# Will this change to a Trainium2 kernel pass its check?

The kernel runs 3 model parts in a row (nomic, lumina, bloom560) on the 8 cores of one Trainium2 chip. It is written with Tile and Bass and kept as a source tree under src/, which a build step joins into one file. The check builds it, runs it in the instruction-level simulator with the race detector on, and compares the outputs with a reference. The source before the change passes.

## The change

~~~diff
--- a/src/bloom/attend.py
+++ b/src/bloom/attend.py
@@ -26,22 +26,31 @@
     k.stream.release(wv, done)
     yield
     k.t["b_vn"] = k.free[1] = act.do([done], nc.scalar.copy, k.at("b_vn")[:], acc)
-def softmax(k, scored):
-    nc, pe, dve, act = k.nc, k.pe, k.dve, k.act
-    s, sn = k.bank(2)[0:32, :], k.bank(0)[0:32, 0:1]
+def scores(k, scored):
+    nc, pe, dve = k.nc, k.pe, k.dve
+    turned, sn = k.bank(2)[:, 0:128].rearrange("p (j b h) -> p j b h", j=4, h=2), k.bank(0)[0:32, 0:1]
     pe.wait(k.t["b_q"], k.free[2], k.free[0])
     for b in range(16):
-        lhsT = k.at("b_qbd")[:, 32 * b : 32 * b + 32]
-        nc.tensor.matmul(s, lhsT, k.at("b_kT")[:, b, :, :], start=b == 0, stop=b == 15)
-        inst = nc.tensor.matmul(sn, lhsT, k.at("b_kn")[:, b : b + 1], start=b == 0, stop=b == 15)
-        if b in (5, 10):
+        for j in range(4):
+            nc.tensor.matmul(turned[:, j, b, :], k.at("b_kT")[:, b, j, :], k.at("b_qbd")[:, 34 * b : 34 * b + 2], start=True, stop=True)
+        inst = nc.tensor.matmul(sn, k.at("b_qbd")[:, 32 * b : 32 * b + 32], k.at("b_kn")[:, b : b + 1], start=b == 0, stop=b == 15)
+        if b == 7:
             yield
     done = pe.tick(inst)
     scored(done)
     yield
+    copied = dve.do([done], nc.vector.tensor_copy, k.at("b_sT")[:], k.bank(2)[:, 0:128])
+    yield
+    pe.wait(copied, k.t["b_ident"])
+    for j in range(4):
+        inst = nc.tensor.transpose(k.bank(2)[0:32, 128 * j : 128 * j + 128], k.at("b_sT")[:, 32 * j : 32 * j + 32], k.at("b_ident")[:])
+    k.t["b_s"] = pe.tick(inst)
+    yield
+def softmax(k):
+    nc, dve, act = k.nc, k.dve, k.act
     sc, pn = k.at("b_sc"), k.at("b_pn")
-    dve.do([done, k.t["b_bias"]], nc.vector.scalar_tensor_tensor, sc[:, 0:512], s, 0.125, k.at("b_bias")[:], MUL, ADD)
-    k.free[2] = k.free[0] = done = dve.do([], nc.vector.tensor_scalar, sc[:, 512:513], sn, 0.125, None, MUL)
+    dve.do([k.t["b_s"], k.t["b_bias"]], nc.vector.scalar_tensor_tensor, sc[:, 0:512], k.bank(2)[0:32, :], 0.125, k.at("b_bias")[:], MUL, ADD)
+    k.free[2] = k.free[0] = done = dve.do([], nc.vector.tensor_scalar, sc[:, 512:513], k.bank(0)[0:32, 0:1], 0.125, None, MUL)
     yield
     done = dve.do([done], nc.vector.tensor_reduce, k.at("b_negm")[:], sc[:], X, MAX, negate=True)
     done = act.do([done], nc.scalar.activation, sc[:], sc[:], EXP, bias=k.at("b_negm")[:], accum_out=k.at("b_sum")[:])
@@ -82,6 +91,7 @@
     yield
     yield from norm(k, k.at("b_x"), k.at("b_x"), ready, "g_a", "b_a")
     yield from project(k)
-    yield from softmax(k, scored)
+    yield from scores(k, scored)
+    yield from softmax(k)
     yield from mix(k)
 
--- a/src/bloom/plan.py
+++ b/src/bloom/plan.py
@@ -7,9 +7,9 @@
 def work(at):
     f = (128, KB, 16)
     return pack(
-        at, ("b_bias", (32, 512), F32), ("b_qbd", (128, 512), BF), ("b_sel", (2, 32), BF), ("b_slope", (2, 1), BF), ("b_neg", (32, 1), F32), ("b_bv", (1, 128), BF),
+        at, ("b_bias", (32, 512), F32), ("b_qbd", (128, 512), BF), ("b_ident", (128, 128), F32), ("b_sel", (2, 32), BF), ("b_slope", (2, 1), BF), ("b_neg", (32, 1), F32), ("b_bv", (1, 128), BF),
         ("b_part0", f, BF), ("b_x16", f, BF), ("b_x", f, BF), ("b_c", f, F32), ("b_sq", f, BF), ("b_ln", (128, 16), F32), ("b_r", (128, 16), F32), ("b_t", f, F32),
-        ("b_hT", f, BF), ("b_hT2", (128, KB, 16, 2), BF), ("b_kn", (128, 16), BF), ("b_vn", (32, 128), BF), ("b_sc", (32, 513), F32),
+        ("b_hT", f, BF), ("b_hT2", (128, KB, 16, 2), BF), ("b_kn", (128, 16), BF), ("b_vn", (32, 128), BF), ("b_sT", (128, 128), F32), ("b_sc", (32, 513), F32),
         ("b_pn", (32, 513), BF), ("b_negm", (32, 1), F32), ("b_sum", (32, 1), F32), ("b_rec", (32, 1), F32), ("b_last", (32, 1), F32), ("b_diag", (32, 32), BF),
         ("b_pT", (128, 4, 32), BF), ("b_half", (128, 16), F32), ("b_mix", (128, 16), BF), ("b_x1", f, F32), ("b_xb", f, BF),
         ("b_pre", (128, 4, 16), F32), ("b_cube", (128, 4, 16), F32), ("b_tanh", (128, 4, 16), F32), ("b_hid", (128, 4, 16), BF), ("b_part", (128, 128), BF),
--- a/src/bloom/setup.py
+++ b/src/bloom/setup.py
@@ -9,6 +9,7 @@
     nc, pool, bias = k.nc, k.pool, k.at("b_bias")
     k.t["b_dist"] = pool.do([pool.now], nc.gpsimd.iota, bias[:].rearrange("p (j n) -> p j n", j=4), [[-1, 4], [-4, 128]], base=S, channel_multiplier=0, allow_small_or_imprecise_dtypes=True)
     k.t["b_zero"] = pool.do([pool.now], nc.gpsimd.memset, k.at("b_qbd")[:], 0.0)
+    k.t["b_ident"] = pool.do([pool.now], nc.gpsimd.tensor_copy, k.at("b_ident")[:], k.ident)
 def run(k, bank):
     nc, pe, dve = k.nc, k.pe, k.dve
     bias, sel, neg = k.at("b_bias"), k.at("b_sel"), k.at("b_neg")
~~~

## Review

The diff adds tiles b_ident and b_sT, a new step scores in src/bloom/attend.py, and a copy of k.ident in src/bloom/setup.py. Where in src/bloom/plan.py does work(at) begin, and what is its byte limit?

~~~text
$ cat -n src/bloom/plan.py | sed -n '1,60p'
1	from src.bloom.config import KB
2	from src.common.arena import pack
3	from src.common.names import BF, F32
4	from src.common.stream import matrix
5	def persist(values, keys):
6	    return {**pack(values, ("b_vv", (128, 16, 2, 4, 64), BF)), **pack(keys, ("b_kT", (128, 16, 4, 128), BF))}
7	def work(at):
8	    f = (128, KB, 16)
9	    return pack(
10	        at, ("b_bias", (32, 512), F32), ("b_qbd", (128, 512), BF), ("b_sel", (2, 32), BF), ("b_slope", (2, 1), BF), ("b_neg", (32, 1), F32), ("b_bv", (1, 128), BF),
11	        ("b_part0", f, BF), ("b_x16", f, BF), ("b_x", f, BF), ("b_c", f, F32), ("b_sq", f, BF), ("b_ln", (128, 16), F32), ("b_r", (128, 16), F32), ("b_t", f, F32),
12	        ("b_hT", f, BF), ("b_hT2", (128, KB, 16, 2), BF), ("b_kn", (128, 16), BF), ("b_vn", (32, 128), BF), ("b_sc", (32, 513), F32),
13	        ("b_pn", (32, 513), BF), ("b_negm", (32, 1), F32), ("b_sum", (32, 1), F32), ("b_rec", (32, 1), F32), ("b_last", (32, 1), F32), ("b_diag", (32, 32), BF),
14	        ("b_pT", (128, 4, 32), BF), ("b_half", (128, 16), F32), ("b_mix", (128, 16), BF), ("b_x1", f, F32), ("b_xb", f, BF),
15	        ("b_pre", (128, 4, 16), F32), ("b_cube", (128, 4, 16), F32), ("b_tanh", (128, 4, 16), F32), ("b_hid", (128, 4, 16), BF), ("b_part", (128, 128), BF),
16	        ("b_total", f, F32), ("b_yT", f, BF), ("b_y2", (16, 1024), BF),
17	    )
18	def loads_keys(ins):
19	    keys = ins["bloom560_k_past"]
20	    return [("b_k", (128, 8, 256), [((0, 0), keys[b : b + 4].rearrange("b h (p j) e -> p (b h) (j e)", j=4))]) for b in range(0, 16, 4)]
21	def loads(ins):
22	    i = lambda n: ins["bloom560_" + n]
23	    qk = ("b_qk", (128, 8, 256), [(0, i("w_q")), (128, i("w_k"))])
24	    return [qk, ("b_v", (128, 8, 128), [(0, i("w_v"))])] + matrix("b_o", i("w_o"), 8, 256) + matrix("b_up", i("w_up"), 8, 256) + matrix("b_down", i("w_down"), 4, 512)
~~~

Lines 7-17 of src/bloom/plan.py show one packed range that begins at the argument at, with no limit in that file; the new tiles push the later ones up. Which lines of src/ call work( or persist( and pack, and which name k.ident, b_ident, b_qbd or a tile's limit?

~~~text
$ grep -rnE 'work\(|persist\(|pack\(|\bident\b|b_ident|b_qbd|LIMIT|limit' src
src/bloom/first.py:12:        inst = nc.tensor.matmul(total, k.ident, k.at("b_px")[:, r, :], start=r == 0, stop=r == 7)
src/bloom/final.py:8:        inst = nc.tensor.matmul(ps, k.ident, k.at("b_parts")[:, r, :], start=r == 0, stop=r == 7)
src/bloom/final.py:14:        inst = nc.tensor.transpose(ps[:, b * 128 : b * 128 + 128], k.at("b_yT")[:, b, :], k.ident)
src/bloom/setup.py:11:    k.t["b_zero"] = pool.do([pool.now], nc.gpsimd.memset, k.at("b_qbd")[:], 0.0)
src/bloom/setup.py:15:    picked = dve.do([k.t["const"]], nc.vector.tensor_copy, sel[:].rearrange("p (b h) -> p b h", b=16), k.ident[0:2, 0:2].unsqueeze(1).to_broadcast([2, 16, 2]))
src/bloom/plan.py:5:def persist(values, keys):
src/bloom/plan.py:6:    return {**pack(values, ("b_vv", (128, 16, 2, 4, 64), BF)), **pack(keys, ("b_kT", (128, 16, 4, 128), BF))}
src/bloom/plan.py:7:def work(at):
src/bloom/plan.py:9:    return pack(
src/bloom/plan.py:10:        at, ("b_bias", (32, 512), F32), ("b_qbd", (128, 512), BF), ("b_sel", (2, 32), BF), ("b_slope", (2, 1), BF), ("b_neg", (32, 1), F32), ("b_bv", (1, 128), BF),
src/bloom/cache.py:17:                inst = nc.tensor.matmul(ps[64 * h : 64 * h + 64, j, :], unit[:, b % 4 * 2 + h, 64 * j : 64 * j + 64], k.ident, start=True, stop=True)
src/bloom/attend.py:18:        dve.do([done, k.t["b_zero"]], nc.vector.tensor_scalar, k.at("b_qbd")[rows, h::34], q[rows, :], k.vec("bloom560_b_q")[rows, :], None, ADD)
src/bloom/attend.py:34:        lhsT = k.at("b_qbd")[:, 32 * b : 32 * b + 32]
src/bloom/attend.py:59:        inst = nc.tensor.transpose(tp[:, j, :], pn[:, 128 * j : 128 * j + 128], k.ident[0:32, 0:32])
src/bloom/attend.py:62:    diag = dve.do([last], nc.vector.tensor_scalar, k.at("b_diag")[:], k.ident[0:32, 0:32], k.at("b_last")[:], None, MUL)
src/common/arena.py:11:def pack(at, *rows):
src/common/core.py:20:    def ident(self):
src/common/core.py:21:        return self.at("ident")[:]
src/common/attn.py:38:            done = pe.tick(self.nc.tensor.matmul(self.bank(bank)[64:65, (t - t0) * 128 : (t - t0) * 128 + 128], self.b["negm"][i % 2][:, t - t0 : t - t0 + 1], self.k.ident, start=True, stop=True))
src/common/consts.py:15:    ident = k.at("ident")[:]
src/common/consts.py:16:    zero = pool.tick(nc.gpsimd.memset(ident, 0.0))
src/common/consts.py:21:    k.t["const"] = pool.tick(nc.gpsimd.affine_select(out=ident, in_=ident, compare_op=mybir.AluOpType.not_equal, fill=1.0, base=0, pattern=[[-1, 128]], channel_multiplier=1))
src/common/consts.py:33:    dve.wait(pe.tick(nc.tensor.transpose(ps, k.at("rows")[0:ROWS, :], k.ident[0:ROWS, 0:ROWS])))
src/common/plan.py:10:    const = pack(0, ("ident", (128, 128), BF), ("ones", (128, 128), BF), ("rows", (128, 128), BF), ("table", (128, 128), F32), ("eps", (128, 3), F32))
src/common/plan.py:11:    kept = lumina.persist(end(const))
src/common/plan.py:14:    over = pack(end(kept), ("l_sum0", received[0], BF), ("l_sum4", received[4], BF), ("l_rows0", (PARTS[0][1], 1536), BF))
src/common/plan.py:15:    recv1 = pack(end(folded), ("l_zsA", (128, 8, 384), BF), ("l_zsB", (128, 8, 384), BF), ("n_recv", (96, 8, 160), BF))
src/common/plan.py:16:    recv2 = pack(
src/common/plan.py:20:    heads = pack(
src/common/plan.py:24:    ring = pack(SLAB - SLOTS * 4096, *((f"ring{i}", (128, 2048), BF) for i in range(SLOTS)))
src/common/plan.py:26:    first = nomic.work(end(heads))
src/common/plan.py:28:    second = lumina.work(heads["qT"].at, end(heads))
src/common/plan.py:29:    low = bloom.persist(second["l_pT1"].end, ring[f"ring{TURNED.start}"].at)
src/common/plan.py:30:    third = bloom.work(low["b_vv"].end)
src/common/plan.py:31:    sum1 = pack(end(low), ("l_sum1", received[1], BF))
src/common/plan.py:32:    h = pack(ring[f"ring{KEPT.stop}"].at, ("l_recvA", (128, 8, 128), BF), ("l_recvB", (128, 8, 64), BF), *((f"l_h2_{q}", shape, BF) for q, shape in received.items()))
src/common/heads.py:16:            inst = nc.tensor.transpose(ps[:, h, :], rot[:, 2 * h : 2 * h + 2, :].rearrange("p n e -> p (n e)"), k.ident)
src/common/heads.py:19:        nc.tensor.transpose(ps[:, 0, :], rot[:, 0:2, :].rearrange("p n e -> p (n e)"), k.ident)
src/common/heads.py:20:        inst = nc.tensor.transpose(ps[0:64, 1, :], rot[:, 2, :], k.ident)
src/nomic/output.py:11:            inst = nc.tensor.transpose(ps[:, i, :], y0T[:, i, 80 * h : 80 * h + 80], k.ident)
(66 lines in all)
~~~

The grep puts the allocation in src/common/plan.py, where line 30 starts bloom.work at the end of b_vv; it also prints the BF ident at line 10 and shows no named limit. Which other groups overlap that range, and which assertions or offsets decide how far the shifted work tiles may reach?

~~~text
$ cat -n src/common/plan.py | sed -n '1,65p'
1	from src.bloom import plan as bloom
2	from src.common.arena import SLAB, Buffer, end, pack
3	from src.common.names import BF, F32
4	from src.lumina import plan as lumina
5	from src.lumina.config import KB, PARTS
6	from src.nomic import plan as nomic
7	SLOTS, KEPT, ONCE, TURNED = 28, range(10, 21), range(4), range(4, 8)
8	BEHIND_OPROJ, BEHIND_SCORES, BEHIND_H2 = range(28, 29), range(29, 33), range(33, 34)
9	def whole():
10	    const = pack(0, ("ident", (128, 128), BF), ("ones", (128, 128), BF), ("rows", (128, 128), BF), ("table", (128, 128), F32), ("eps", (128, 3), F32))
11	    kept = lumina.persist(end(const))
12	    folded = lumina.folded(end(kept))
13	    received = {q: (128, 8, KB * n) for q, (_, n) in enumerate(PARTS)}
14	    over = pack(end(kept), ("l_sum0", received[0], BF), ("l_sum4", received[4], BF), ("l_rows0", (PARTS[0][1], 1536), BF))
15	    recv1 = pack(end(folded), ("l_zsA", (128, 8, 384), BF), ("l_zsB", (128, 8, 384), BF), ("n_recv", (96, 8, 160), BF))
16	    recv2 = pack(
17	        end(folded), *((n, (128, 8, 128), BF) for n in ("b_x16s", "b_px", "b_parts")), ("b_every", (128, 8, 16), BF), ("l_mixA", (128, 8, 128), BF), ("l_mixB", (128, 8, 64), BF),
18	        *((f"l_rows{q}", (PARTS[q][1], 1536), BF) for q in (2, 3)),
19	    )
20	    heads = pack(
21	        max(end(recv1), end(recv2)), ("qT", (128, 3, 1024), BF), ("kT", (128, 3, 1280), BF), ("v", (128, 10, 3, 65), BF),
22	        *((f"{n}{i}", s, t) for i in range(2) for n, s, t in (("part", (128, 4, 3), F32), ("negm", (128, 4), BF), ("recip", (128, 4), F32))),
23	    )
24	    ring = pack(SLAB - SLOTS * 4096, *((f"ring{i}", (128, 2048), BF) for i in range(SLOTS)))
25	    down = lumina.sums(ring["ring0"].at)
26	    first = nomic.work(end(heads))
27	    tabs = lumina.tables(end(first))
28	    second = lumina.work(heads["qT"].at, end(heads))
29	    low = bloom.persist(second["l_pT1"].end, ring[f"ring{TURNED.start}"].at)
30	    third = bloom.work(low["b_vv"].end)
31	    sum1 = pack(end(low), ("l_sum1", received[1], BF))
32	    h = pack(ring[f"ring{KEPT.stop}"].at, ("l_recvA", (128, 8, 128), BF), ("l_recvB", (128, 8, 64), BF), *((f"l_h2_{q}", shape, BF) for q, shape in received.items()))
33	    late_slots = {
34	        f"ring{i}": Buffer(at + 4096 * j, [128, 2048], BF)
35	        for at, slots in ((down["l_part1"].end, BEHIND_OPROJ), (low["b_kT"].at, BEHIND_SCORES), (h["l_h2_2"].at, BEHIND_H2))
36	        for j, i in enumerate(slots)
37	    }
38	    assert late_slots["ring28"].end == ring[f"ring{ONCE.stop - 1}"].end and end(second) <= low["b_vv"].end and end(third) <= ring["ring0"].at
39	    assert low["b_kT"].end == ring[f"ring{TURNED.stop - 1}"].end == late_slots["ring32"].end
40	    n_w = {"n_w": Buffer(folded["l_w"].at, [128, 3, 6, 192], BF)}
41	    rows = {f"l_rows{q}": Buffer({**over, **recv2}[n].at, [PARTS[q][1], 1536], BF) for q, n in ((1, "l_mixA"), (4, "l_rows0"))}
42	    late = {f"l_sum{q}": Buffer(h[n].at, list(received[q]), BF) for q, n in ((2, "l_h2_1"), (3, "l_recvA"))}
43	    assert late["l_sum3"].end <= h["l_h2_1"].at and late["l_sum2"].end <= h["l_h2_2"].at
44	    assert end(over) <= end(folded) and end(tabs) <= ring["ring0"].at and end(h) <= SLAB
45	    assert end(sum1) <= ring[f"ring{KEPT.start}"].at, f"{end(sum1)} past slot {KEPT.start} at {ring[f'ring{KEPT.start}'].at}"
46	    parts = [const, kept, folded, over, recv1, recv2, heads, first, tabs, second, down, low, third, sum1, ring, h, late, late_slots, n_w, rows]
47	    out = {name: b for part in parts for name, b in part.items()}
48	    assert sum(map(len, parts)) == len(out), "two buffers of one name"
49	    return out
50	def loads(ins):
51	    n_o, n_ffn = nomic.loads(ins)
52	    l_qkv, l_o, l_ffn = lumina.loads(ins)
53	    return lumina.loads_mod(ins) + n_o + n_ffn[:18] + l_qkv + n_ffn[18:] + bloom.loads_keys(ins), l_o + l_ffn + bloom.loads(ins), "b_k"
~~~

Lines 26-30 and 44 answer this: nomic.work and lumina.tables lie below ring0, as does bloom.work (line 38 asserts end(third)), so live ranges may overlap. How large are the nomic tiles that precede, by the shapes in src/nomic/plan.py?

~~~text
$ grep -rnE 'def (work|tables|persist|folded|sums|end|pack)\b|^SLAB|^    (at|f|return).*|\("[a-z]\w*", |f"\w*\{|^(KB|PARTS|SPANS|[A-Z]+) *=' src/nomic/plan.py
5:def work(at):
6:    keep = pack(at, ("n_own", (80, 2, 768), BF), ("n_ownT", (128, KB, OWN), BF))
7:    front = pack(
8:        end(keep), ("n_cos", (128, KT, 32), BF), ("n_sin", (128, KT, 2, 32), BF), ("n_sinr", (128, KT, 32), BF), *((f"n_{n}{i}", (128, 6, 64), BF) for i in range(2) for n in ("raw", "rb", "rot")),
9:        ("n_xT", (128, KB, KT * 128), BF), ("n_x0", (128, 5, 768), BF), ("n_x1", (128, 5, 768), BF),
11:    attn = pack(end(keep), ("n_mix", (128, QT, 192), BF), ("n_send", (96, 8, OWN), BF), ("n_pT0", (128, KT, 384), BF), ("n_pT1", (128, KT, 384), BF))
13:        attn["n_pT0"].at, ("n_res", (128, KB, OWN), F32), ("n_ln", (128, OWN), F32), ("n_r", (128, OWN), F32), ("n_y0T", (128, KB, OWN), BF),
14:        ("n_c", (128, KB, OWN), F32), ("n_sq", (128, KB, OWN), BF), ("n_xb", (128, KB, OWN), BF),
15:        ("n_hid", (128, FB, OWN), BF), *((f"n_{n}{i}", (128, 3, OWN), F32) for i in range(2) for n in ("tanh", "silu")),
16:        ("n_y0", (80, 2, 768), BF),
18:    return {**keep, **front, **attn, **tail}
20:    ffn = []
21:    for c in range(3):
22:        for n in ("gate", "up"):
23:            ffn += matrix(f"n_{n}", ins[f"nomic_w_{n}"][:, c * 1024 : c * 1024 + 1024], 2, 1024)
24:    return matrix("n_o", ins["nomic_w_o"], 8, 256, 96), ffn + matrix("n_down", ins["nomic_w_down"], 8, 256)
~~~

Line 29 of src/common/plan.py places the values after l_pT1 from lumina.work, and line 27 places lumina.tables after nomic.work. Which shapes do lumina.work, lumina.persist and lumina.folded in src/lumina/plan.py give, as terms of the offset where bloom.work starts?

~~~text
$ cat -n src/lumina/plan.py | sed -n '1,50p'
1	from src.common.arena import pack
2	from src.common.names import BF, F32
3	from src.common.stream import matrix
4	from src.lumina.config import D, KB, KT, MOST, OWN, PARTS
5	def persist(at):
6	    return pack(
7	        at, ("l_cond", (128, 2, 12), F32), ("l_c12", (128, 12), BF), ("l_own", (128, 9), F32), ("l_mod", (128, 8, 9), F32), ("l_scale", (128, 2, 12), F32),
8	        ("l_shift", (128, 12), BF), ("l_xT", (128, 6, OWN), BF), ("l_ln", (128, OWN), F32), ("l_r", (128, OWN), F32),
9	    )
10	def folded(at):
11	    return pack(at, ("l_w", (128, 6, 576), BF), ("l_wt", (128, 576), F32), ("l_bias", (128, 576), BF), ("l_ones", (128, 128), BF))
12	def tables(at):
13	    return pack(at, ("l_cos", (128, KT, 32), BF), ("l_sin", (128, KT, 32), BF), ("l_gain", (128, 2, 64), BF), ("l_tabs", (128, 2, 2, KT, 64), BF))
14	def work(heads, at):
15	    front = pack(
16	        at, ("l_c6", (128, 6, OWN), F32), ("l_sq6", (128, 6, OWN), BF), ("l_zA", (128, 3, OWN), BF), ("l_zB", (128, 3, OWN), BF),
17	        *((f"l_{n}{i}", s, t) for i in range(2) for n, s, t in (
18	            ("raw", (128, 6, 64), BF), ("ra", (128, 6, 64), BF), ("rb", (128, 6, 64), BF),
19	            ("sqh", (128, 6, 64), BF), ("ss", (128, 6), F32), ("lnh", (128, 6), F32), ("rs", (128, 6), F32))),
20	        *((f"l_rot{i}", (128, 6, 64), BF) for i in range(3)),
21	    )
22	    attn = pack(at, ("l_pT0", (128, KT, 512), BF), ("l_pT1", (128, KT, 512), BF))
23	    tail = pack(
24	        heads, ("l_res", (128, KB, OWN), F32), *((f"l_h{q}", (128, KB, n), BF) for q, (_, n) in enumerate(PARTS)), ("l_c", (128, KB, OWN), F32),
25	        *((f"l_{n}{i}", (128, 256), F32) for i in range(2) for n in ("tanh", "silu")), *((f"l_hid{i}", (128, 4, 256), BF) for i in range(2)),
26	    )
27	    over = {**pack(tail["l_tanh0"].at, ("l_mT", (128, KB, OWN), BF), ("l_sq", (128, KB, OWN), BF)), **pack(tail["l_h0"].at, ("l_xb", (128, KB, OWN), BF))}
28	    assert tail["l_hid1"].end <= attn["l_pT1"].end and tail["l_res"].end <= at
29	    last = pack(tail["l_c"].at, *((f"l_{n}{i}", (128, KB, MOST), t) for n, t in (("y", F32), ("yT", BF)) for i in range(2)))
30	    sums = pack(tail["l_hid1"].end, ("l_s", (128, 4, KB * MOST), F32))
31	    return {**front, **attn, **tail, **over, **last, **sums}
32	def sums(at):
33	    return pack(at, *((f"l_part{i}", (128, 8 * KB * MOST), BF) for i in range(2)))
34	def loads_mod(ins):
35	    w = ins["lumina_w_mod"]
36	    return [("l_wmod", (128, 4, 384), [(0, w[u * 512 : u * 512 + 512, c * 384 : c * 384 + 384])]) for c in range(3) for u in range(3)]
37	def loads(ins):
38	    qkv = []
39	    for u in range(4):
40	        rows = slice(u * 384, u * 384 + 384)
41	        qkv.append(("l_qkv", (128, 3, 576), [(192 * i, ins[f"lumina_w_{n}"][rows, :]) for i, n in enumerate("kqv")]))
42	    ffn = [unit for n in ("gate", "up", "down") for unit in matrix(f"l_{n}", ins[f"lumina_w_{n}"], 4, 512)]
43	    return qkv, loads_o(ins["lumina_w_o"]), ffn
44	def loads_o(w):
45	    out = []
46	    for c in range(0, D, 512):
47	        for u in range(2):
48	            out.append(("l_o", (128, 4, 512), [((0, 0), w[768 * u : 768 * u + 768, c : c + 512].rearrange("(k q) c -> q k c", q=192)[0:128])]))
49	        pairs = w[:, c : c + 512].rearrange("(m two q) c -> two q m c", two=2, q=192)
50	        out.append(("l_o", (128, 4, 512), [((64 * two, 0), pairs[two, 128:192]) for two in range(2)]))
~~~

These two files gave the shapes; bias, b_qbd, b_ident lie past b_vv and likely within nomic.work's tail. Line 44 of src/common/plan.py stays unaffected. In src/schedule.py, which begins the kernel's order, when do the bloom setup steps run against nomic and lumina?

~~~text
$ cat -n src/schedule.py | sed -n '1,80p'
1	from src.bloom import attend as b_attend
2	from src.bloom import cache, final, setup
3	from src.bloom import ffn as b_ffn
4	from src.common import consts, heads
5	from src.common.arena import SLAB
6	from src.common.core import Core
7	from src.common.exchange import Exchange
8	from src.common.names import BF
9	from src.common.plan import BEHIND_H2, BEHIND_OPROJ, BEHIND_SCORES, loads, whole
10	from src.common.section import section
11	from src.common.warm import warm
12	from src.lumina import attend as l_attend
13	from src.lumina import ffn as l_ffn
14	from src.lumina import fold, mod, z
15	from src.lumina import inputs as l_inputs
16	from src.lumina import oproj as l_oproj
17	from src.lumina import qkv as l_qkv
18	from src.lumina.config import PARTS
19	from src.nomic import attend, ffn, inputs, oproj, output, qkv
20	def nomic(k, ex):
21	    with section(k, "nomic_attention"):
22	        inputs.load_weights(k)
23	        inputs.load(k)
24	        consts.fill(k)
25	        consts.load(k)
26	        heads.fill(k)
27	        fold.fill(k)
28	        k.stream.feed()
29	        l_inputs.load(k)
30	        warm(k, 7, 10)
31	        attention = attend.attention(k)
32	        qkv.run(k, lambda: mod.silu(k, 6), lambda: (consts.table(k, 4), attention.start(0, 2)))
33	        attention.run()
34	    ex.send("n_mix", k.at("n_send")[:])
35	    with section(k, "modulation"):
36	        mod.product(k, 5)
37	    ex.send("mod", k.at("l_own")[:])
38	    with section(k, "nomic_tail", k.dve):
39	        k.nc.scalar.preload_act_table_set(k.EXP_LN)
40	        heads.clear_max(k)
41	        l_inputs.tables(k)
42	        warm(k, 7, 6)
43	        oproj.run(k)
44	        ffn.run(k)
45	        z.run(k)
46	    ex.send("zA", k.at("l_zA")[:].rearrange("p b c -> p (b c)"))
47	    with section(k, "nomic_rows"):
48	        fold.split_bias(k)
49	        output.run(k)
50	    ex.send("zB", k.at("l_zB")[:].rearrange("p b c -> p (b c)"))
51	    with section(k, "bloom_keys"):
52	        cache.keys(k, 0)
53	    store_own_y0(k)
54	def lumina(k, ex):
55	    with section(k, "lumina_attention", k.dve):
56	        attention = l_attend.attention(k)
57	        l_qkv.run(k, lambda: k.stream.go("b_qk", k.pe.now), attention)
58	        k.section.finish(k.pool, [k.at(n) for n in ("l_zsA", "l_zsB", "l_w")], k.pe.now)
59	        setup.load(k)
60	        setup.constants(k)
61	        cache.load_values(k)
62	        attention.run()
63	    ex.send_to_first("y0", k.at("n_y0")[:].rearrange("p h c -> p (h c)"), lambda: store_y0(k, ex))
64	    ex.next_group()
65	    ex.send("mixA", k.at("l_mixA")[:])
66	    ex.send("mixB", k.at("l_mixB")[:])
67	    with section(k, "lumina_oproj"):
68	        l_oproj.run(k)
69	    for q in range(len(PARTS)):
70	        with section(k, f"lumina_h{q}"):
71	            l_oproj.part(k, q)
72	        if q < 2:
73	            send_h(k, ex, q)
74	    ex.send("x16", k.at("b_x16")[:].rearrange("p b t -> p (b t)"))
75	    with section(k, "lumina_wait"):
76	        k.nc.scalar.preload_act_table_set(k.EXP_TANH)
77	        k.stream.open(BEHIND_OPROJ, k.pe.now)
78	        warm(k, 4, 24)
79	def send_h(k, ex, q):
80	    ex.send(f"h2_{q}", k.at(f"l_h{q}")[:].rearrange("p b j -> p (b j)"))
~~~

Lines 51-75 of src/schedule.py show setup.load and setup.constants before attention.run, then n_y0 and b_x16 sent. Which config constants and pack rule settle the offsets, and which tiles does setup load?

~~~text
$ grep -rnE '^[A-Z, ]+ = [^j]*$|aligned|\"b_(x16|part0|bv|sel|slope|neg|x)\"|\"n_y0\"|(at|end) = |at \+|def (load|constants|send_to_first|next_group|store_y0|store_own_y0|finish)\b' src
src/bloom/first.py:5:    k.t["b_part0"] = k.dve.do([ready], k.nc.vector.tensor_copy, k.at("b_part0")[:, o : o + n, :], products[:, :, 0, :])
src/bloom/first.py:6:    return k.t["b_part0"]
src/bloom/first.py:16:    return dve.do([done], nc.vector.tensor_tensor, k.at("b_x")[:], k.at("b_t")[:], res, ADD)
src/bloom/config.py:2:SHARDS = {
src/bloom/config.py:16:B, D, FF, S = 16, 1024, 4096, 512
src/bloom/config.py:17:KB = D // 128
src/bloom/config.py:18:EPS = 1e-5
src/bloom/setup.py:4:def load(k):
src/bloom/setup.py:6:    sem.tick(k.nc.sync.dma_start(k.at("b_slope")[:], k.ins["bloom560_slope"][:].unsqueeze(1)))
src/bloom/setup.py:7:    k.t["b_small"] = sem.tick(k.nc.sync.dma_start(k.at("b_bv")[:], k.ins["bloom560_b_v"][:].unsqueeze(0)))
src/bloom/setup.py:8:def constants(k):
src/bloom/setup.py:14:    bias, sel, neg = k.at("b_bias"), k.at("b_sel"), k.at("b_neg")
src/bloom/setup.py:17:    done = pe.do([picked, k.t["b_small"], k.free[bank]], nc.tensor.matmul, ps, sel[:], k.at("b_slope")[:], start=True, stop=True)
src/bloom/plan.py:10:        at, ("b_bias", (32, 512), F32), ("b_qbd", (128, 512), BF), ("b_sel", (2, 32), BF), ("b_slope", (2, 1), BF), ("b_neg", (32, 1), F32), ("b_bv", (1, 128), BF),
src/bloom/plan.py:11:        ("b_part0", f, BF), ("b_x16", f, BF), ("b_x", f, BF), ("b_c", f, F32), ("b_sq", f, BF), ("b_ln", (128, 16), F32), ("b_r", (128, 16), F32), ("b_t", f, F32),
src/bloom/ffn.py:26:    k.free[0] = done = dve.do([done], nc.vector.tensor_tensor, x1[:], y, k.at("b_x")[:], ADD)
src/bloom/cache.py:12:        at = bank + b % 4
src/bloom/attend.py:22:    pe.do([k.free[1], k.t["b_small"], wide], nc.tensor.matmul, acc, k.ones[0:1, 0:32], k.at("b_bv")[:], start=True, stop=False)
src/bloom/attend.py:83:    yield from norm(k, k.at("b_x"), k.at("b_x"), ready, "g_a", "b_a")
src/schedule.py:63:    ex.send_to_first("y0", k.at("n_y0")[:].rearrange("p h c -> p (h c)"), lambda: store_y0(k, ex))
src/schedule.py:74:    ex.send("x16", k.at("b_x16")[:].rearrange("p b t -> p (b t)"))
src/schedule.py:100:        k.section.finish(k.pool, [k.at("b_part0")], k.t["b_part0"])
src/schedule.py:101:    ex.send("b_part0", k.at("b_part0")[:].rearrange("p b t -> p (b t)"))
src/schedule.py:164:def store_own_y0(k):
src/schedule.py:165:    out, y0 = k.outs[0], k.at("n_y0")
src/schedule.py:169:def store_y0(k, ex):
src/common/section.py:13:    def finish(self, lane, tensors, *tickets):
src/common/arena.py:2:SLAB = 212_736
src/common/arena.py:3:BYTES = {BF: 2, F32: 4}
src/common/arena.py:10:        self.end = at + (n + 31) // 32 * 32
src/common/arena.py:15:        at = out[name].end
src/common/stream.py:40:        end = len(self.loads) if self.held is None else self.held
src/common/names.py:2:BF = mybir.dt.bfloat16
src/common/names.py:4:ADD, SUB, MUL, MAX, POW = (getattr(mybir.AluOpType, n) for n in ("add", "subtract", "mult", "max", "pow"))
src/common/names.py:5:X = mybir.AxisListType.X
src/common/names.py:6:EXP, LN, TANH, SQUARE, COPY, IDENT = (getattr(mybir.ActivationFunctionType, n) for n in ("Exp", "Ln", "Tanh", "Square", "Copy", "Identity"))
src/common/consts.py:3:VECTORS = (
src/common/consts.py:8:ROWS = sum(n for _, n in VECTORS)
src/common/consts.py:9:FIRST = {name: (sum(n for _, n in VECTORS[:i]), n) for i, (name, n) in enumerate(VECTORS)}
src/common/consts.py:22:def load(k):
(93 lines in all)
~~~

The grep shows pack rounds to 32 bytes and SLAB is 212736; it printed no nomic QT, so n_y0's offset is open. setup.py lines 4-8 load slope and bv. Line 100 finishes b_part0 alone: how does src/schedule.py run b_attend after n_y0's send?

~~~text
$ cat -n src/schedule.py | sed -n '79,158p'
79	def send_h(k, ex, q):
80	    ex.send(f"h2_{q}", k.at(f"l_h{q}")[:].rearrange("p b j -> p (b j)"))
81	def after(n, side):
82	    for _ in range(n):
83	        yield
84	    yield from side
85	def advance(side, n):
86	    for _ in range(n):
87	        next(side, None)
88	def once(n, call):
89	    for _ in range(n):
90	        yield
91	    call()
92	def both(*sides):
93	    while [side for side in sides if next(side, side) is not side]:
94	        yield
95	def lumina_ffn_and_bloom(k, ex):
96	    with section(k, "lumina_ffn0", k.act):
97	        l_ffn.take(k)
98	        l_ffn.hidden(k, 0, once(1, lambda: k.stream.go(None, k.pe.now)))
99	        l_ffn.down(k, 0, iter(()))
100	        k.section.finish(k.pool, [k.at("b_part0")], k.t["b_part0"])
101	    ex.send("b_part0", k.at("b_part0")[:].rearrange("p b t -> p (b t)"))
102	    ex.send("sum0", l_ffn.part(k, 0))
103	    send_h(k, ex, 2)
104	    bloom = after(5, b_attend.steps(k, lambda scored: k.stream.open(BEHIND_SCORES, scored)))
105	    ffn_part(k, 1, bloom, after(7, l_ffn.rows(k, 0)))
106	    ex.send("sum1", l_ffn.part(k, 1))
107	    send_h(k, ex, 3)
108	    send_h(k, ex, 4)
109	    ex.next_group()
110	    ffn_part(k, 2, bloom, after(6, l_ffn.rows(k, 1)), behind=lambda: k.stream.open(BEHIND_H2, k.pe.now), drain=bloom, sent="b_mix")
111	    ex.send("b_mix", k.at("b_mix")[:])
112	    ex.send("sum2", l_ffn.part(k, 2))
113	    send_y1(k, ex, 0)
114	    send_y1(k, ex, 1)
115	    ffn_part(k, 3, iter(()), after(6, l_ffn.rows(k, 2)))
116	    ex.send("sum3", l_ffn.part(k, 3))
117	    send_y1(k, ex, 2)
118	    ffn_part(k, 4, iter(()))
119	    ex.send("sum4", l_ffn.part(k, 4))
120	    bloom, rows = b_ffn.steps(k), {q: l_ffn.last_rows(k, q) for q in (3, 4)}
121	    with section(k, "lumina_tail", k.dve):
122	        k.nc.scalar.preload_act_table_set(k.EXP_LN)
123	        advance(bloom, 3)
124	        advance(rows[3], 1)
125	        advance(bloom, 1)
126	        advance(rows[3], 1)
127	        advance(bloom, 4)
128	        k.nc.scalar.preload_act_table_set(k.EXP_TANH)
129	        advance(bloom, 4)
130	        advance(rows[4], 1)
131	        advance(bloom, 1)
132	        k.section.finish(k.dve, [k.at("b_part")], k.t["b_part"])
133	        advance(rows[4], 1)
134	    send_y1(k, ex, 3)
135	    ex.send("b_parts", k.at("b_part")[:])
136	    send_y1(k, ex, 4)
137	    with section(k, "bloom_final"):
138	        final.run(k)
139	    k.nc.scalar.dma_start(k.outs[2][:, :], k.at("b_y2")[:])
140	def ffn_part(k, q, bloom, rows=iter(()), behind=None, drain=iter(()), sent=None):
141	    with section(k, f"lumina_ffn{q}", k.act):
142	        side = both(bloom, rows)
143	        l_ffn.hidden(k, q, side)
144	        if behind:
145	            behind()
146	        l_ffn.down(k, q, side)
147	        for _ in both(rows, drain):
148	            pass
149	        if sent:
150	            k.section.finish(k.pool, [k.at(sent)], k.t[sent])
151	def pieces(q):
152	    t0, n = PARTS[q]
153	    for h in range(2):
154	        a, b = max(t0, 64 * h), min(t0 + n, 64 * h + 64)
155	        if a < b:
156	            yield h, a - 64 * h, slice(a - t0, b - t0)
157	def send_y1(k, ex, q):
158	    y1, mine = k.outs[1][:, :].rearrange("(h r j) c -> h r j c", h=2, r=8), k.at(f"l_rows{q}")
~~~

Line 63 of src/schedule.py hands n_y0 to send_to_first, and the later writes of bloom.work tiles may reach n_y0's bytes. Does src/common/exchange.py show a wait on a sent buffer before next_group or a later send?

~~~text
$ cat -n src/common/exchange.py | sed -n '1,75p'
1	from contextlib import ExitStack
2	from concourse.libnrt import PhysicalAddress, get_dma_mask_from_physical, logical_to_physical_core_id
3	from concourse.mybir import EngineType
4	CORES = 8
5	ARMS = 256
6	ALL = [list(range(CORES))]
7	GATHER, SCATTER = ("R p c -> S p R c", "repeat"), ("R p s f -> s p R f", "rearrange")
8	FIRST = ("to core 0", None)
9	GROUPS = (
10	    {"mod": ("l_mod", GATHER), "n_mix": ("n_recv", SCATTER), "zA": ("l_zsA", GATHER), "zB": ("l_zsB", GATHER), "y0": ("y0_rows", FIRST)},
11	    {"mixA": ("l_recvA", SCATTER), "mixB": ("l_recvB", SCATTER), "x16": ("b_x16s", GATHER), **{f"h2_{q}": (f"l_h2_{q}", GATHER) for q in range(5)},
12	     "b_part0": ("b_px", GATHER), **{f"sum{q}": (f"l_sum{q}", SCATTER) for q in range(2)}},
13	    {"b_mix": ("b_every", GATHER), "b_parts": ("b_parts", GATHER), **{f"sum{q}": (f"l_sum{q}", SCATTER) for q in range(2, 5)},
14	     **{f"y1_{q}": (f"y1_rows{q}", FIRST) for q in range(5)}},
15	)
16	class Exchange:
17	    def __init__(self, k, dram):
18	        self.k, self.dram, self.stack, self.group = k, dram, ExitStack(), -1
19	    def next_group(self):
20	        self.stack.close()
21	        self.group += 1
22	        self.transfers = GROUPS[self.group]
23	        self.outs = {name: self.dram[buf][:, :] if buf in self.dram else self.k.at(buf)[:] for name, (buf, _) in self.transfers.items()}
24	        self.cc = self.stack.enter_context(self.k.tc.collective(replica_groups=ALL, shared_outs=list(self.outs.values()), sems=len(self.outs)))
25	    def send(self, name, src):
26	        pattern, form = self.transfers[name][1]
27	        out, sem = self._out_and_sem(name)
28	        inc = self.cc.remote_dma_broadcast_einops(out, src, remote_sem=sem, **{form: pattern})
29	        self.cc.wait_inc(sem, inc, acquire=[out])
30	    def send_to_first(self, name, src, store=None):
31	        (out, sem), n = self._out_and_sem(name), src.shape[0]
32	        for arm in self.k.tc.SwitchCoreId([EngineType.Pool, EngineType.SP], n=ARMS):
33	            rank = arm.logical % CORES
34	            if rank == 0:
35	                self.cc.wait_inc(sem, sum(_mask(arm, r).bit_count() for r in range(1, CORES)), acquire=[out])
36	                if store:
37	                    store()
38	            else:
39	                to = _address(arm, 0)
40	                self.cc.remote_dma(out[n * rank : n * rank + n, 0 : src.shape[1]], src, remote_sem=sem, pid=to.pnc, routing_id=to.rid, dma_engine_mask=_mask(arm, rank))
41	    def _out_and_sem(self, name):
42	        return self.outs[name], self.cc.sems[list(self.transfers).index(name)]
43	    def close(self):
44	        self.stack.close()
45	def _physical(arm, rank):
46	    return logical_to_physical_core_id(arm.logical - arm.logical % CORES + rank, int(arm) // 128)
47	def _address(arm, rank):
48	    return PhysicalAddress.from_phys(_physical(arm, rank))
49	def _mask(arm, rank):
50	    return get_dma_mask_from_physical(_physical(arm, rank), _physical(arm, 0))
~~~

Lines 104-105 of src/schedule.py start b_attend in lumina_ffn1, after next_group at line 64 has left group 0; exchange.py lines 25-29 show no local wait on a source. Which constants KT, QT, FB and OWN fix the offsets?

~~~text
$ grep -rnE '^(KB|KT|QT|FB|OWN|MOST|PARTS|B|S|D|FF|T|[A-Z]+(, [A-Z]+)+) = .*(//|[0-9]|\()|^(from|import) .*section|^def section|^class Section|^        (yield|self\.k\.tc|for|with|self\.tc|tc\.|return|pool\.|lane\.|k\.tc).*(tile|release|section|tensors|wait_all|barrier)' src
src/bloom/config.py:16:B, D, FF, S = 16, 1024, 4096, 512
src/bloom/config.py:17:KB = D // 128
src/schedule.py:10:from src.common.section import section
src/schedule.py:70:        with section(k, f"lumina_h{q}"):
src/common/section.py:2:class Section:
src/common/section.py:17:def section(k, name, by=None):
src/common/arena.py:30:        return self.tensors[name]
src/common/names.py:4:ADD, SUB, MUL, MAX, POW = (getattr(mybir.AluOpType, n) for n in ("add", "subtract", "mult", "max", "pow"))
src/common/names.py:6:EXP, LN, TANH, SQUARE, COPY, IDENT = (getattr(mybir.ActivationFunctionType, n) for n in ("Exp", "Ln", "Tanh", "Square", "Copy", "Identity"))
src/common/plan.py:7:SLOTS, KEPT, ONCE, TURNED = 28, range(10, 21), range(4), range(4, 8)
src/common/exchange.py:7:GATHER, SCATTER = ("R p c -> S p R c", "repeat"), ("R p s f -> s p R f", "rearrange")
src/nomic/config.py:7:T, D, FF = 1280, 768, 3072
src/nomic/config.py:8:KB = D // 128
src/nomic/config.py:9:FB = FF // 128
src/nomic/config.py:11:QT, KT = 5, 10
src/nomic/config.py:13:OWN = 160
src/lumina/config.py:12:T, D, FF = 1024, 1536, 4096
src/lumina/config.py:13:KB = D // 128
src/lumina/config.py:14:FB = 4
src/lumina/config.py:16:QT = KT = 8
src/lumina/config.py:18:OWN = 128
src/lumina/config.py:19:PARTS = ((0, 16), (16, 32), (48, 32), (80, 32), (112, 16))
src/lumina/config.py:20:MOST = max(n for _, n in PARTS)
~~~

Line 13 of src/common/section.py defines finish(lane, tensors, tickets), and src/schedule.py wraps nomic_tail, nomic_rows and lumina_attention in sections. Does leaving a section order every engine and DMA queue, so that a later tile may reuse the bytes of n_y0?

~~~text
$ cat -n src/common/section.py | sed -n '1,60p'
1	from contextlib import contextmanager
2	class Section:
3	    def __init__(self, k):
4	        self.k, self.done, self.listed, self.counts = k, {}, set(), {}
5	    def mark(self, lane, tensors):
6	        if lane.name not in self.k.marks:
7	            self.k.marks[lane.name] = self.k.tc.alloc_semaphore(f"mark_{lane.name}")
8	        sem = self.k.marks[lane.name]
9	        self.counts[sem] = self.counts.get(sem, 0) + 1
10	        lane.engine.nop().then_inc(sem, 1)
11	        self.done[sem, self.counts[sem]] = [t[:] for t in tensors]
12	        self.listed |= {t.name for t in tensors}
13	    def finish(self, lane, tensors, *tickets):
14	        lane.wait(*tickets)
15	        self.mark(lane, tensors)
16	@contextmanager
17	def section(k, name, by=None):
18	    k.section, lane = s, by = Section(k), by or k.pool
19	    with k.tc.tile_critical(name=name, done=s.done):
20	        yield
21	        lane.wait(k.pe.now, k.act.now, k.dve.now, k.pool.now)
22	        aps = (getattr(x, "bass_ap", None) for inst in k.nc.cur_bb.bb.instructions for x in (*inst.ins, *inst.outs))
23	        used = {ap.tensor.name for ap in aps if ap is not None} - s.listed
24	        s.mark(lane, [t for t in (*k.arena.tensors.values(), *k.arena.psum) if t.name in used])
~~~

Leaving a section waits on four engines and marks its tensors, but not DMA queues. Configs give QT 5, KT 10, FB 24: n_y0 lies at H+39552 to H+42624, H being end(heads); b_hT2 now reaches H+39680. Does src/common/arena.py allocate tensors so overlapping names are ordered?

~~~text
$ cat -n src/common/arena.py | sed -n '1,50p'
1	from src.common.names import BF, F32
2	SLAB = 212_736
3	BYTES = {BF: 2, F32: 4}
4	class Buffer:
5	    def __init__(self, at, shape, dtype):
6	        self.at, self.shape, self.dtype = at, shape, dtype
7	        n = BYTES[dtype]
8	        for s in shape[1:]:
9	            n *= s
10	        self.end = at + (n + 31) // 32 * 32
11	def pack(at, *rows):
12	    out = {}
13	    for name, shape, dtype in rows:
14	        out[name] = Buffer(at, list(shape), dtype)
15	        at = out[name].end
16	    assert at <= SLAB, f"{name} ends at {at}"
17	    return out
18	def end(plan):
19	    return max(b.end for b in plan.values())
20	class Arena:
21	    def __init__(self, nc, base, plan):
22	        self.nc, self.base, self.plan = nc, base, plan
23	        self.tensors = {}
24	        self.psum = [nc.alloc_psum_tensor(f"banks{i}", [128, 1024], F32) for i in range(0, 8, 2)]
25	        self.bank_free = [None] * 8
26	    def at(self, name):
27	        if name not in self.tensors:
28	            b = self.plan[name]
29	            self.tensors[name] = self.nc.alloc_sbuf_tensor_at(name, b.shape, b.dtype, offset=self.base + b.at)
30	        return self.tensors[name]
31	    def bank(self, i, dtype=F32, n=1):
32	        ap = self.psum[i // 2][:, i % 2 * 512 : (i % 2 + n) * 512]
33	        return ap if dtype == F32 else ap.bitcast(dtype)
~~~

Arena.at gives each name a fixed offset with no ordering of its own, so order between overlapping names rests on waits, sections and whatever Tile adds, which those lines do not show. Bank 2 is F32 and 512 columns wide, so the new products fit. Does the changed kernel build, run and match?

## Verdict

1. The change computes bloom scores transposed, copies them to b_sT and turns them back on the PE with an F32 identity. Later bloom tiles move up by 512 bytes, then by 1024 after b_vn.
2. Values: line 18 of src/bloom/attend.py writes columns h::34 of b_qbd, so 34b and 34b+1 are the nonzero pair of batch b. Column 32j+2b+h of b_sT becomes row 2b+h, columns 128j onward: the old layout.
3. Bank 2: the copy waits for the products, the transposes wait for the copy and b_ident, and the softmax waits for b_s, which also follows the bank 0 products. free[2] and free[0] are set after the softmax reads.
4. Slots on b_kT: scored receives the ticket after the last product, as before. It opens one step earlier; the stream's order was not read, so this is open.
5. Memory: with H = end(heads) = 48704, bloom.work starts at H+32768 and takes 16128 bytes, ending at 97600. ring0 starts at 212736-114688 = 98048. It fits.
6. Overlap: n_y0 ends at H+42624, and b_hT2, b_kn, b_vn and b_sT now reach its bytes from H+39552. The old b_sc reached them already. Group 0 is left at schedule.py line 64, before these writes; whether that, or Tile, orders the DMA reads was not read. This weighs most, stays open, and likely holds.
7. b_ident is written in the pool's order beside b_qbd, over nomic_tail tiles whose section has ended.

Forecast: passes.

## The check

~~~text
tile_stack_nomic_lumina_bloom560.py: 45 modules, 1828 lines
Relative error of output 0 in the simulator: 3.199e-03
Relative error of output 1 in the simulator: 3.838e-03
Relative error of output 2 in the simulator: 6.015e-03
1 passed
~~~

## What the pass rests on

The run passed with three relative errors below 6.1e-3, which does not show which order matters. The PE waits for the ticket copied before it overwrites bank 2. Which file do the lanes behind the tickets in src/common/core.py come from?

~~~text
$ cat -n src/common/core.py | sed -n '1,70p'
1	from src.common import consts
2	from src.common.arena import Arena
3	from src.common.lanes import Lane
4	from src.common.plan import KEPT, ONCE, SLOTS
5	from src.common.stream import Stream
6	class Core:
7	    EXP_LN, EXP_TANH = "natural_log_exp_and_others", "exp_and_others"
8	    def __init__(self, tc, ins, outs, base, plan):
9	        nc = tc.nc
10	        self.tc, self.nc, self.ins, self.outs = tc, nc, ins, outs
11	        self.marks, self.section = {}, None
12	        self.pe, self.act, self.dve, self.pool, self.sp = (
13	            Lane(tc, e, n) for e, n in ((nc.tensor, "pe"), (nc.scalar, "act"), (nc.vector, "dve"), (nc.gpsimd, "pool"), (nc.sync, "sp"))
14	        )
15	        self.arena = Arena(nc, base, plan)
16	        self.at, self.bank, self.free = self.arena.at, self.arena.bank, self.arena.bank_free
17	        self.stream = Stream(self, SLOTS, KEPT, ONCE)
18	        self.t = {}
19	    @property
20	    def ident(self):
21	        return self.at("ident")[:]
22	    @property
23	    def ones(self):
24	        return self.at("ones")[:]
25	    @property
26	    def eps(self):
27	        return {e: self.at("eps")[:, i : i + 1] for i, e in enumerate((1e-5, 1e-6))}
28	    def vec(self, name):
29	        return consts.vec(self, name)
~~~

The step scores in src/bloom/attend.py yields once between the vector copy and its wait, and lines 105 and 110 of src/schedule.py interleave the bloom steps with lumina's ffn steps. Do l_ffn's instructions at such a yield make the PE wait for a later vector ticket, which would cover the copy too?

~~~text
$ cat -n src/lumina/ffn.py | sed -n '1,80p'
1	from src.bloom import first
2	from src.common.names import ADD, BF, MUL, TANH
3	from src.lumina.config import FB, KB, PARTS
4	from src.lumina.mod import mod
5	def take(k):
6	    k.t["l_ffn"] = {name: [k.stream.take(f"l_{name}") for _ in range(3)] for name in ("gate", "up", "down")}
7	def weights(k, name, b, f):
8	    units = k.t["l_ffn"][name]
9	    return units[f // 4][:, b, f % 4 * 128 : f % 4 * 128 + 128] if name == "down" else units[b // 4][:, b % 4, f * 128 : f * 128 + 128]
10	def part(k, q):
11	    size = 8 * KB * PARTS[q][1]
12	    return k.at(f"l_part{q % 2}")[:, 0:size].rearrange("p (r c) -> p r c", r=8)
13	def hidden(k, q, side):
14	    nc, pe, act, dve = k.nc, k.pe, k.act, k.dve
15	    x, hid = k.at(f"l_h2_{q}")[:].rearrange("p r (b j) -> p b r j", b=KB), k.at(f"l_hid{q % 2}")
16	    act_free, w = k.t.get(f"l_hid_free{q % 2}"), 8 * PARTS[q][1]
17	    for f in range(FB):
18	        i = f % 2
19	        banks, done = (4 + i, 6 + i), []
20	        tanh, silu = k.at(f"l_tanh{i}")[:, 0:w], k.at(f"l_silu{i}")[:, 0:w]
21	        for bank, name in zip(banks, ("gate", "up")):
22	            ps = k.bank(bank)[:, 0:w]
23	            pe.wait(k.free[bank])
24	            for b in range(KB):
25	                inst = nc.tensor.matmul(ps, weights(k, name, b, f), x[:, b], start=b == 0, stop=b == KB - 1)
26	            done.append(pe.tick(inst))
27	            if bank == banks[0]:
28	                t = act.do([done[0], k.t.get(f"l_tanh{i}")], nc.scalar.activation, tanh, ps, TANH, scale=0.5)
29	                s = k.free[bank] = k.t[f"l_tanh{i}"] = dve.do([t], nc.vector.scalar_tensor_tensor, silu, tanh, 1.0, ps, ADD, MUL)
30	            if f < FB - 1 and (w > 128 or bank == banks[1]):
31	                next(side, None)
32	        if (q, f) == (len(PARTS) - 1, FB - 1):
33	            for unit in k.t["l_ffn"]["gate"] + k.t["l_ffn"]["up"]:
34	                k.stream.release(unit, done[1])
35	        k.free[banks[1]] = k.t["l_hid"] = dve.do([s, done[1], act_free], nc.vector.scalar_tensor_tensor, hid[:, f, 0:w], silu, 0.5, ps, MUL, MUL)
36	    next(side, None)
37	def down(k, q, side):
38	    nc, pe, act = k.nc, k.pe, k.act
39	    n = PARTS[q][1]
40	    w, hid = 8 * n, k.at(f"l_hid{q % 2}")
41	    per, out = 512 // w, part(k, q).rearrange("p r (o j) -> p o r j", o=KB)
42	    pe.wait(k.t["l_hid"])
43	    for o in range(0, KB, per):
44	        left = (KB - o) // per - 1
45	        bank = 7 - left % 4
46	        pe.wait(k.free[bank])
47	        for i in range(per):
48	            for b in range(FB):
49	                inst = nc.tensor.matmul(k.bank(bank)[:, w * i : w * i + w], weights(k, "down", b, o + i), hid[:, b, 0:w], start=b == 0, stop=b == FB - 1)
50	        done = pe.tick(inst)
51	        src = k.bank(bank)[:, 0 : w * per].rearrange("p (o r j) -> p o r j", o=per, r=8)
52	        taken = first.part(k, o, per, src, done) if q == 0 and o < 8 else None
53	        k.free[bank] = copied = act.do([done, taken], nc.scalar.copy, out[:, o : o + per], src)
54	        if left == 2:
55	            k.section.finish(act, [k.arena.psum[2]], copied)
56	        next(side, None)
57	    k.t[f"l_hid_free{q % 2}"] = done
58	    k.section.finish(k.pool, [k.at(f"l_part{q % 2}")], copied)
59	def rows(k, q):
60	    nc, pe, act, dve = k.nc, k.pe, k.act, k.dve
61	    t0, n = PARTS[q]
62	    parts, s = k.at(f"l_sum{q}"), k.at("l_s")[:, :, 0 : KB * n]
63	    for i in range(4):
64	        dve.do([], nc.vector.tensor_tensor, s[:, i, :], parts[:, i, :], parts[:, i + 4, :], ADD)
65	        if i % 2:
66	            yield
67	    for i, m in ((0, 2), (1, 3), (0, 1)):
68	        done = dve.do([dve.now], nc.vector.tensor_tensor, s[:, i, :], s[:, i, :], s[:, m, :], ADD)
69	    yield
70	    ready = residual(k, q, slice(0, KB), s[:, 0, :], done)[1]
71	    for half in range(2):
72	        yield
73	        done = turn(k, q, half, 3, ready)
74	        lane, copy = (act, nc.scalar.copy) if half else (dve, nc.vector.tensor_copy)
75	        k.free[3] = lane.do([done], copy, k.at(f"l_rows{q}")[:, 768 * half : 768 * half + 768], k.bank(3, BF)[0:n, 0:768])
76	def last_rows(k, q):
77	    nc, pe, act, dve = k.nc, k.pe, k.act, k.dve
78	    n = PARTS[q][1]
79	    parts, w, sums, ready, done = k.at(f"l_sum{q}"), KB // 2 * n, [], [], []
80	    for half in range(2):
~~~

hidden offers 7 side steps and down 6 for a 32-token part; down's PE waits at line 46 take hidden's vector tickets on the first visit to a bank and the scalar engine's (line 53) on a later one, behind line 42's wait for the vector ticket l_hid. hidden's come from bank readers recorded earlier. How many steps precede the copy in src/bloom/attend.py, so that the copy and the transposes fall in one section?

~~~text
$ cat -n src/bloom/attend.py | sed -n '1,80p'
1	from src.bloom import first
2	from src.bloom.norm import norm
3	from src.common.names import ADD, BF, EXP, MAX, MUL, X
4	def project(k):
5	    nc, pe, dve, act, hT = k.nc, k.pe, k.dve, k.act, k.t["b_hT"]
6	    wide = dve.do([hT], nc.vector.tensor_copy, k.at("b_hT2")[:], k.at("b_hT")[:].unsqueeze(3).to_broadcast([128, 8, 16, 2]))
7	    qk, wv = k.stream.take("b_qk"), k.stream.take("b_v")
8	    acc = k.bank(0)[:, 0:32].rearrange("p (n t) -> p n t", n=2)
9	    pe.wait(hT, k.free[0])
10	    for n in range(2):
11	        for b in range(8):
12	            inst = nc.tensor.matmul(acc[:, n, :], qk[:, b, n * 128 : n * 128 + 128], k.at("b_hT")[:, b, :], start=b == 0, stop=b == 7)
13	    done = pe.tick(inst)
14	    k.stream.release(qk, done)
15	    q = acc[:, 0, :]
16	    for h in range(2):
17	        rows = slice(64 * h, 64 * h + 64)
18	        dve.do([done, k.t["b_zero"]], nc.vector.tensor_scalar, k.at("b_qbd")[rows, h::34], q[rows, :], k.vec("bloom560_b_q")[rows, :], None, ADD)
19	    k.t["b_q"] = k.free[0] = dve.do([], nc.vector.tensor_scalar, k.at("b_kn")[:], acc[:, 1, :], k.vec("bloom560_b_k"), None, ADD)
20	    yield
21	    acc = k.bank(1)[0:32, 0:128]
22	    pe.do([k.free[1], k.t["b_small"], wide], nc.tensor.matmul, acc, k.ones[0:1, 0:32], k.at("b_bv")[:], start=True, stop=False)
23	    for b in range(8):
24	        inst = nc.tensor.matmul(acc, k.at("b_hT2")[:, b, :, :].rearrange("p t h -> p (t h)"), wv[:, b, :], start=False, stop=b == 7)
25	    done = pe.tick(inst)
26	    k.stream.release(wv, done)
27	    yield
28	    k.t["b_vn"] = k.free[1] = act.do([done], nc.scalar.copy, k.at("b_vn")[:], acc)
29	def scores(k, scored):
30	    nc, pe, dve = k.nc, k.pe, k.dve
31	    turned, sn = k.bank(2)[:, 0:128].rearrange("p (j b h) -> p j b h", j=4, h=2), k.bank(0)[0:32, 0:1]
32	    pe.wait(k.t["b_q"], k.free[2], k.free[0])
33	    for b in range(16):
34	        for j in range(4):
35	            nc.tensor.matmul(turned[:, j, b, :], k.at("b_kT")[:, b, j, :], k.at("b_qbd")[:, 34 * b : 34 * b + 2], start=True, stop=True)
36	        inst = nc.tensor.matmul(sn, k.at("b_qbd")[:, 32 * b : 32 * b + 32], k.at("b_kn")[:, b : b + 1], start=b == 0, stop=b == 15)
37	        if b == 7:
38	            yield
39	    done = pe.tick(inst)
40	    scored(done)
41	    yield
42	    copied = dve.do([done], nc.vector.tensor_copy, k.at("b_sT")[:], k.bank(2)[:, 0:128])
43	    yield
44	    pe.wait(copied, k.t["b_ident"])
45	    for j in range(4):
46	        inst = nc.tensor.transpose(k.bank(2)[0:32, 128 * j : 128 * j + 128], k.at("b_sT")[:, 32 * j : 32 * j + 32], k.at("b_ident")[:])
47	    k.t["b_s"] = pe.tick(inst)
48	    yield
49	def softmax(k):
50	    nc, dve, act = k.nc, k.dve, k.act
51	    sc, pn = k.at("b_sc"), k.at("b_pn")
52	    dve.do([k.t["b_s"], k.t["b_bias"]], nc.vector.scalar_tensor_tensor, sc[:, 0:512], k.bank(2)[0:32, :], 0.125, k.at("b_bias")[:], MUL, ADD)
53	    k.free[2] = k.free[0] = done = dve.do([], nc.vector.tensor_scalar, sc[:, 512:513], k.bank(0)[0:32, 0:1], 0.125, None, MUL)
54	    yield
55	    done = dve.do([done], nc.vector.tensor_reduce, k.at("b_negm")[:], sc[:], X, MAX, negate=True)
56	    done = act.do([done], nc.scalar.activation, sc[:], sc[:], EXP, bias=k.at("b_negm")[:], accum_out=k.at("b_sum")[:])
57	    yield
58	    yield
59	    done = dve.do([done], nc.vector.reciprocal, k.at("b_rec")[:], k.at("b_sum")[:])
60	    k.t["b_pn"] = dve.do([done], nc.vector.tensor_scalar, pn[:], sc[:], k.at("b_rec")[:], None, MUL)
61	    yield
62	def mix(k):
63	    nc, pe, dve, act = k.nc, k.pe, k.dve, k.act
64	    pn, pT = k.at("b_pn"), k.at("b_pT")
65	    tp = k.bank(0, BF)[:, 0:128].rearrange("p (j r) -> p j r", j=4)
66	    pe.wait(k.t["b_pn"], k.free[0])
67	    for j in range(4):
68	        inst = nc.tensor.transpose(tp[:, j, :], pn[:, 128 * j : 128 * j + 128], k.ident[0:32, 0:32])
69	    k.free[0] = turned = act.do([pe.tick(inst)], nc.scalar.copy, pT[:], tp)
70	    last = dve.do([k.t["b_pn"]], nc.vector.tensor_copy, k.at("b_last")[:], pn[:, 512:513])
71	    diag = dve.do([last], nc.vector.tensor_scalar, k.at("b_diag")[:], k.ident[0:32, 0:32], k.at("b_last")[:], None, MUL)
72	    yield
73	    o = k.bank(1)[:, 0:64].rearrange("p (b c) -> p b c", b=16)
74	    pe.do([diag, k.t["b_vn"], k.free[1]], nc.tensor.matmul, o[:, :, 0::3], k.at("b_vn")[:], k.at("b_diag")[:].rearrange("p (b h) -> p b h", h=2), start=True, stop=False, skip_group_check=True)
75	    pe.wait(turned, k.t["b_vv"])
76	    for b in range(16):
77	        for h in range(2):
78	            for j in (0, 2):
79	                values = k.at("b_vv")[:, b, h, j : j + 2, :].rearrange("p j e -> p (j e)")
80	                inst = nc.tensor.matmul(o[:, b, 2 * h : 2 * h + 2], values, pT[:, j : j + 2, 2 * b + h], start=False, stop=(b, h, j) == (15, 1, 2), skip_group_check=True)
~~~

The arrangement rests on the PE's wait for the ticket copied. pe.wait, tick and do come from src/common/lanes.py, which src/schedule.py's Core imports. Does Lane.wait skip a ticket or add any other wait, so that dropping copied would still leave the PE behind the vector engine?

~~~text
$ cat -n src/common/lanes.py | sed -n '1,50p'
1	class Lane:
2	    def __init__(self, tc, engine, name):
3	        self.engine, self.name = engine, name
4	        self.sem, self.count, self.seen = tc.alloc_semaphore(name), 0, {}
5	    def tick(self, inst):
6	        inst.then_inc(self.sem, 1)
7	        self.count += 1
8	        return self, self.count
9	    def wait(self, *tickets):
10	        for ticket in tickets:
11	            source, count = ticket or (self, 0)
12	            if self.seen.get(source.name, 0) < count:
13	                self.engine.wait_ge(source.sem, count)
14	                self.seen[source.name] = count
15	    def do(self, tickets, call, *args, **kw):
16	        self.wait(*tickets)
17	        return self.tick(call(*args, **kw))
18	    @property
19	    def now(self):
20	        return self, self.count
21	class Load:
22	    def __init__(self, tc, name):
23	        self.sem, self.name, self.count = tc.alloc_semaphore(name), name, 0
24	    def tick(self, inst):
25	        inst.then_inc(self.sem, 16)
26	        self.count += 16
27	        return self, self.count
~~~

Lane.wait drops tickets already seen from a lane and adds no other wait, so copied is the PE's newest vector ticket unless one comes between. project has 2 yields, scores 2 before the copy. How many yields come before them in norm?

~~~text
$ grep -rnE 'def |yield|bank|pe\.' src/bloom/norm.py
4:def norm(k, x, xb, ready, gain, bias, by_act=False):
11:    yield
16:    yield
17:    yield
18:    yield
~~~

The grep shows four yields in src/bloom/norm.py; it does not settle which banks norm uses. Counted from the attend lines, the copy and the transposes likely both fall in lumina_ffn2, one side step apart. Without the ticket copied, does the race detector find the transposes unordered against the vector engine's copy?

The PE's wait for copied at line 44 of src/bloom/attend.py guards two things: the transposes read b_sT after the vector engine has written it, and they overwrite bank 2 after the vector engine has read it. With that ticket gone, b_ident's ticket comes from the pool lane and says nothing of the copy. The PE's matmuls at lines 23-25 of src/lumina/ffn.py fall between the two, likely without a newer vector ticket, so the race detector should report b_sT or bank 2.

~~~diff
--- a/src/bloom/attend.py
+++ b/src/bloom/attend.py
@@ -41,7 +41,7 @@
     yield
     copied = dve.do([done], nc.vector.tensor_copy, k.at("b_sT")[:], k.bank(2)[:, 0:128])
     yield
-    pe.wait(copied, k.t["b_ident"])
+    pe.wait(k.t["b_ident"])
     for j in range(4):
         inst = nc.tensor.transpose(k.bank(2)[0:32, 128 * j : 128 * j + 128], k.at("b_sT")[:, 32 * j : 32 * j + 32], k.at("b_ident")[:])
     k.t["b_s"] = pe.tick(inst)
~~~

Data race: the build should succeed, and the race detector should stop the run with a RaceCondition between the PE's transposes and the vector engine's tensor_copy, on b_sT or on PSUM bank 2.

~~~text
tile_stack_nomic_lumina_bloom560.py: 45 modules, 1828 lines
E   concourse.bass_interp.WorkerRaceCondition: Worker process crashed during simulation: 1 (exit code 1), 2 (exit code 1), 3 (exit code 1), 4 (exit code 1), 5 (exit code 1), 6 (exit code 1), 7 (exit code 1), 8 (exit code 1)
E   Worker 1 raised bass_rust.RaceCondition: Single-core race (core 0)
E   READ(timed_kernel/b_sT_5472) without proper synchronization with prior op WRITE(timed_kernel/b_sT_5472) which is DVE instruction #436, but this READ is only synchronized with DVE instructions through #434.
E   Prior Instruction I-5474 : DVE TensorCopy wait:S[pe]>=515 out=[dt.float32@timed_kernel/b_sT_5472_set:[[128, 128], [1, 128]]] in=[dt.float32@banks2_set:[[1024, 128], [1, 128]]]  update:S[dve]++1 layer=timed_kernel
E   Current Instruction I-5495 :  PE Matmult wait:S[pool]>=30 out=[dt.float32@banks2_set:[[1024, 32], [1, 128]]] in=[dt.float32@timed_kernel/b_ident_3198_set:[[128, 128], [1, 128]], dt.float32@timed_kernel/b_sT_5472_set:[[128, 128], [1, 32]]] start_tensor_calc=True stop_tensor_calc=True is_transpose=True tile_size=(128, 32) tile_position=(0, 0)  layer=timed_kernel
E   Prior WRITE AP: PhysicalAccessPattern(ap=[[128, 128], [1, 128]], offset=0, dtype=dt.float32, dynamic_ap_info=None, memref='timed_kernel/b_sT_5472', memsetref='timed_kernel/b_sT_5472_set', shape_register=None, bass_ap=None)
E   Current READ AP: PhysicalAccessPattern(ap=[[128, 128], [1, 32]], offset=0, dtype=dt.float32, dynamic_ap_info=None, memref='timed_kernel/b_sT_5472', memsetref='timed_kernel/b_sT_5472_set', shape_register=None, bass_ap=None)
E   Shadow view of prior WRITE:2590
E   Shadow view of current READ:2593
E   Prior Instruction Traceback:
E     File "test_sim_stack_nomic_lumina_bloom560.py", line 1161, in test_tile_stack_nomic_lumina_bloom560
E       _rtest()
E     File "test_sim_stack_nomic_lumina_bloom560.py", line 867, in test_tile_stack_nomic_lumina_bloom560
E       _ret = tile_stack_nomic_lumina_bloom560_kernel(tc, ins, outs)
E     File "src/main.py:8, in tile_stack_nomic_lumina_bloom560_kernel
E       schedule__run(tc, ins, outs)
E     File "src/schedule.py:187, in schedule__run
E       schedule__lumina_ffn_and_bloom(k, ex)
E     File "src/schedule.py:110, in schedule__lumina_ffn_and_bloom
E       schedule__ffn_part(k, 2, bloom, schedule__after(6, lumina_ffn__rows(k, 1)), behind=lambda: k.stream.open(common_plan__BEHIND_H2, k.pe.now), drain=bloom, sent="b_mix")
E     File "src/schedule.py:143, in schedule__ffn_part
E       lumina_ffn__hidden(k, q, side)
E     File "src/lumina/ffn.py:31, in lumina_ffn__hidden
E       next(side, None)
E     File "src/schedule.py:93, in schedule__both
E       while [side for side in sides if next(side, side) is not side]:
E     File "src/schedule.py:84, in schedule__after
E       yield from side
E     File "src/bloom/attend.py:94, in bloom_attend__steps
E       yield from bloom_attend__scores(k, scored)
E     File "src/bloom/attend.py:42, in bloom_attend__scores
E       copied = dve.do([done], nc.vector.tensor_copy, k.at("b_sT")[:], k.bank(2)[:, 0:128])
E     File "src/common/lanes.py:17, in do
E       return self.tick(call(*args, **kw))
E   Current Instruction Traceback:
E     File "test_sim_stack_nomic_lumina_bloom560.py", line 1161, in test_tile_stack_nomic_lumina_bloom560
E       _rtest()
E     File "test_sim_stack_nomic_lumina_bloom560.py", line 867, in test_tile_stack_nomic_lumina_bloom560
E       _ret = tile_stack_nomic_lumina_bloom560_kernel(tc, ins, outs)
E     File "src/main.py:8, in tile_stack_nomic_lumina_bloom560_kernel
...
E     File "src/bloom/attend.py:46, in bloom_attend__scores
E       inst = nc.tensor.transpose(k.bank(2)[0:32, 128 * j : 128 * j + 128], k.at("b_sT")[:, 32 * j : 32 * j + 32], k.at("b_ident")[:])
E   caused by RuntimeError: in instruction I-5495: OpDebugInfo(OpDebugInfoData { op_name: None, tensorizer_id: None, filename: Some("tile_stack_nomic_lumina_bloom560.py"), lineno: Some(683), bass_funcname: Some("bloom_attend__scores"), kernel_name: Some("test_tile_stack_nomic_lumina_bloom560:timed_kernel"), 
E   (The other workers' errors are in this exception's `raised`, and on stderr.)
1 failed
~~~

## Why

In scores of src/bloom/attend.py, the vector engine copies the first 128 columns of bank 2 into b_sT, and the PE waits for that copy's ticket, copied, before it transposes b_sT back into bank 2. With copied dropped and b_ident's pool ticket kept, the run ended in a RaceCondition: the PE's read of b_sT was synchronized with DVE instructions only through #434, while the copy is #436. The race reported is on b_sT; the runs do not isolate the overwrite of bank 2, nor the order between n_y0's send and the bloom tiles over its bytes. In these runs, the PE's read of a tile written by the vector engine held where the PE waited on that write's ticket, as mix does with b_pn, and failed where only the pool's ticket was left at that wait.

Read before the verdict: src/bloom/plan.py:1-60, src/common/plan.py:1-65, src/lumina/plan.py:1-50, src/schedule.py:1-80, src/schedule.py:79-158, src/common/exchange.py:1-75, src/common/section.py:1-60, src/common/arena.py:1-50.
